# Will this change to a Trainium2 kernel pass its check?

The kernel runs 3 model parts in a row (retnet, t5enc, opt) on the 8 cores of one Trainium2 chip. It is written with Tile and Bass and kept as a source tree under src/, which a build step joins into one file. The check builds it, runs it in the instruction-level simulator with the race detector on, and compares the outputs with a reference. The source before the change passes.

## The change

~~~diff
--- a/src/common/partial.py
+++ b/src/common/partial.py
@@ -1,6 +1,6 @@
 from concourse import bass
 from src.common.evacuate import plus
-from src.common.names import CORES, P
+from src.common.names import ALU, CORES, P
 from src.common.tensor import product
 from src.common.views import rows
 PAIRS = CORES // 2
@@ -13,10 +13,10 @@
 def keep(nc, h, bank, own, q):
     cols = slice(h * P, (h + 1) * P)
     return plus(nc, own[:, cols], rows(owners(bank)[:, bass.ds(q, 1), :]), own[:, cols])
-def add_up(nc, out, own, received, counter=None):
+def add_up(nc, out, own, received, counter=None, engine=None):
     for x in range(PAIRS - 1):
         last = x == PAIRS - 2
-        inst = plus(nc, out if last else own, own, received[:, x])
+        inst = (engine or nc.vector).tensor_tensor(out if last else own, own, received[:, x], ALU.add)
         if counter:
             n = counter.step(inst)
             if not last:
--- a/src/common/peers.py
+++ b/src/common/peers.py
@@ -42,19 +42,11 @@
                 self.cc.remote_dma_fused(fused, local_sem=local)
             elif instead:
                 instead()
-    def arrived(self, key, masks, aps, hold=False):
-        inc = sum(m.bit_count() for m in masks)
-        return self.cc.wait_inc(self.slot(key), inc, acquire=aps, block_collective=hold)
+    def arrived(self, key, masks, aps):
+        return self.cc.wait_inc(self.slot(key), sum(m.bit_count() for m in masks), acquire=aps)
     def to_sibling(self, key, dst, src, sources=()):
         self.send(lambda rank: [(1, src, dst, key, ANY)], sources=sources)
         return self.arrived(key, [ANY], [dst])
-    def to_all(self, key, near, buf, src):
-        self.send(lambda rank: [(x, src, buf[:, rank], key, m) for x, m in SHARE.items()], sources=[src])
-        self.arrived(key, SHARE.values(), [buf])
-        mine = lambda rank: zip(range(rank % 2, CORES, 2), SHARE.values())
-        self.send(lambda rank: [(1, buf[:, r], buf[:, r], near, m) for r, m in mine(rank)], sources=[buf])
-    def arrived_at(self, near, buf, hold=False):
-        return self.arrived(near, SHARE.values(), [buf], hold)
     def to_parity(self, key, buf, src):
         self.send(lambda rank: [(x, src, buf[:, rank // 2], key, m) for x, m in SHARE.items()])
         return self.arrived(key, SHARE.values(), [buf])
--- a/src/retnet/ffn.py
+++ b/src/retnet/ffn.py
@@ -5,7 +5,7 @@
 from src.common.tensor import blocks, every, product, turn
 from src.common.views import rows
 from src.retnet.attn import turn_rows
-from src.retnet.config import CW, DV, EARLY, H, NE, NJ
+from src.retnet.config import CW, DV, EARLY, H, NB, NE, NJ
 def out_proj(L, b):
     L.o_ps[b] = L.bank([CW])
     product(L.nc, L.o_ps[b][:], [(L.mr[b][:, h, j, :], L.wo[:, h, j, :]) for h in range(H) for j in range(NE)])
@@ -44,7 +44,8 @@
         keep(nc, h, bank, L.x1[b], L.register(nc.vector, "pair"))
     L.ffn_block.swap(("part", b), ("read", b), L.part_in[b], out, slice(0, 2))
 def send_rows(L, b):
-    add_up(L.nc, L.y[:, b, :], L.x1[b][:], L.part_in[b][:].rearrange("p x h f -> p x (h f)"))
+    engine = L.nc.gpsimd if b >= NB - 2 else L.nc.vector
+    add_up(L.nc, L.y[:, b, :], L.x1[b][:], L.part_in[b][:].rearrange("p x h f -> p x (h f)"), engine=engine)
     L.rows.send(L.rows_block, ("rows", b), b, L.y[:, b, :], sent="sent")
     L.rows.arrive(L.rows_block, ("rows", b), b)
 
--- a/src/t5enc/config.py
+++ b/src/t5enc/config.py
@@ -15,7 +15,6 @@
 SSQ_GROUPS = ((0,), (1,), (2, 3), (4, 5))
 N_HID = 4
 LOCAL = 3
-LOCAL_ATTENTION = 3
 NEAR, NEAR_OF = 8192, "kqv"
 SN_O = 0
 PB_O = SN_O + N_SN * T * 4
@@ -32,7 +31,7 @@
     A8 M3 A9 N4 P10 Y3 P11 X1 M4 A10 A11 N5 O2 M5 F0.0 O3
 """
 FEED_FORWARD = """
-    F0.1 X2 F0.2 F0.3 X3 O4 O5 X4 F0.4 X5 w L0 G1 L1 G2 L2 D0 G3.0 L3 D1 W0 Z0 G4.1 z0 D2 n W1 Z1 G5.2 L4 W2
+    F0.1 X2 F0.2 F0.3 X3 O4 O5 X4 F0.4 X5 L0 G1 L1 G2 L2 D0 G3.0 L3 D1 W0 Z0 G4.1 z0 D2 n W1 Z1 G5.2 L4 W2
 """
 LEFT = 3, 4, 5
 def input_shard_spec():
--- a/src/t5enc/layer.py
+++ b/src/t5enc/layer.py
@@ -3,7 +3,7 @@
 from src.common.order import bind_all, run as run_order
 from src.common.program import Layer
 from src.t5enc.attn import attend, normalize, scores, softmax, transpose_mix, transpose_p
-from src.t5enc.config import ATTENTION, FEED_FORWARD, HAND_OVER, LEFT, LOCAL, LOCAL_ATTENTION, NF, NT, P, SSQ_GROUPS, START
+from src.t5enc.config import ATTENTION, FEED_FORWARD, HAND_OVER, LEFT, LOCAL, NF, NT, P, SSQ_GROUPS, START
 from src.t5enc.ffn import (
     add_rows, down, down_part, ffn_unit, ffn_up, hand_out, keep_own, residual_rows, send_hid, send_out, send_parts, store_out,
     take_residual,
@@ -39,7 +39,7 @@
         late_constants(self)
     def run(self, more):
         shared = [self.near[0][:], *(in_use(t) for t in self.near[1:]), *(t[:] for t in (*self.xy, *self.ssq))]
-        with self.exchange.block(4 * NT + len(SSQ_GROUPS), shared, local=LOCAL_ATTENTION) as self.block:
+        with self.exchange.block(2 * NT + len(SSQ_GROUPS), shared) as self.block:
             self.bank = self.banks["attention"]
             run_order(ATTENTION, self.attention_steps())
         self.register(self.nc.vector, "pair")
@@ -57,11 +57,11 @@
     def attention_steps(self):
         def mix(i):
             transpose_mix(self, i)
-            self.block.to_all(("mix", i), ("mix near", i), mix_view(self, i), self.mixt[i % 2][:])
+            self.block.gather(("mix", i), mix_view(self, i), self.mixt[i % 2][:])
             if i != 1:
                 arrive_mix(i)
         def arrive_mix(i, hold=False):
-            self.block.arrived_at(("mix near", i), mix_view(self, i), hold)
+            self.block.arrive(("mix", i), [mix_view(self, i)], hold)
         return {
             "M": mix, "H": lambda i: arrive_mix(i, hold=True),
             **bind_all(
@@ -95,5 +95,5 @@
             if k is not None:
                 send_out(self, k)
             send_hid(self, i)
-        return {"F": up, "G": unit, "w": lambda: self.block.finish(), **bind_all(self, D=down, E=(add_rows, send_out), W=store_out)}
+        return {"F": up, "G": unit, **bind_all(self, D=down, E=(add_rows, send_out), W=store_out)}
 
--- a/src/t5enc/wo.py
+++ b/src/t5enc/wo.py
@@ -33,8 +33,7 @@
     square(nc, by_m(L.sq[i % N_XY][:]), xy)
 def send_xy(L, i):
     nc = L.nc
-    L.block.to_all(("xy", i), ("xy near", i), xy_view(L, i), L.xyp[i % N_XY][:])
-    L.block.arrived_at(("xy near", i), xy_view(L, i))
+    L.block.share(("xy", i), xy_view(L, i), L.xyp[i % N_XY][:])
     sq, bank = L.sq[i % N_XY], L.bank()
     product(nc, bank[:, 0:1], [(sq[:, m * P:(m + 1) * P], L.ones[:, 0:1]) for m in range(2)])
     n = ssq_group(i)
~~~

## Review

Nothing has been printed yet beyond the change itself, which replaces to_all and arrived_at by gather, share and arrive, drops a local argument and a finish step, and moves some additions to gpsimd. Which files define or use gather, share, arrive, exchange, Peers and finish?

~~~text
$ grep -rnE 'def (gather|share|arrive|block|finish|swap|send)\b|\.(gather|share|arrive|finish|to_all|arrived_at|arrived)\(|Peers|Exchange|exchange|add_up|LOCAL' src
src/retnet/config.py:32:LOCAL = 3
src/retnet/startup.py:19:        start.loads.finish()
src/retnet/layer.py:1:from src.common.exchange import Block
src/retnet/layer.py:5:from src.retnet.config import EARLY, LOCAL, NB, NJ, ORDER_ATTN, ORDER_DOWN, ORDER_FFN, ORDER_LAST_MIX, P
src/retnet/layer.py:31:        with self.exchange.block(1, [self.xall[:]], ring=True) as block:
src/retnet/layer.py:33:            block.share("x_t", self.xall[:], self.xown[:])
src/retnet/layer.py:40:        with self.exchange.block(len(arrive), arrive, stream="mix") as self.mix_block:
src/retnet/layer.py:48:        with self.exchange.block(len(arrive) + NB, arrive, stream="ffn", local=LOCAL) as self.ffn_block:
src/retnet/layer.py:51:        with self.exchange.block(NB + 1, self.rows.blocks, stream="rows") as self.rows_block:
src/retnet/layer.py:58:        self.ffn_block.finish()
src/retnet/attn.py:2:from src.common.exchange import slots
src/retnet/attn.py:47:    L.mix_block.share(("mix", b), slots(L.mr[b][:]), rows(L.mixT[b][:]))
src/retnet/ffn.py:4:from src.common.partial import PAIRS, add_up, keep, owners, partial_product
src/retnet/ffn.py:23:    block.share(("x1", b), L.x1r[b][:], L.x1s[b][:])
src/retnet/ffn.py:47:    add_up(L.nc, L.y[:, b, :], L.x1[b][:], L.part_in[b][:].rearrange("p x h f -> p x (h f)"))
src/retnet/ffn.py:49:    L.rows.arrive(L.rows_block, ("rows", b), b)
src/schedule.py:48:        program.exchange.check()
src/common/handover.py:11:    def send(self, block, key, i, src, sent=None):
src/common/handover.py:13:        block.gather(key, self.slots(i), src, sent=sent)
src/common/handover.py:14:    def arrive(self, block, key, i, hold=False):
src/common/handover.py:15:        return block.arrive(key, [self.slots(i)], hold)
src/common/partial.py:16:def add_up(nc, out, own, received, counter=None):
src/common/peers.py:9:class Peers:
src/common/peers.py:29:    def finish(self):
src/common/peers.py:32:    def send(self, transfers, tracked=False, local=None, instead=None, sources=()):
src/common/peers.py:50:        return self.arrived(key, [ANY], [dst])
src/common/peers.py:53:        self.arrived(key, SHARE.values(), [buf])
src/common/peers.py:57:        return self.arrived(near, SHARE.values(), [buf], hold)
src/common/peers.py:60:        return self.arrived(key, SHARE.values(), [buf])
src/common/peers.py:61:    def swap(self, key, read, buf, src, part):
src/common/peers.py:65:        return self.arrived(key, SWAP.values(), [buf[:, :, part]])
src/common/peers.py:69:        arrived = lambda: self.arrived(key, [mask(x) for x in others], [dst[:, x] for x in others])
src/common/stream.py:64:    def finish(self):
src/common/exchange.py:4:from src.common.peers import Peers
src/common/exchange.py:12:class Exchange:
src/common/exchange.py:16:    def block(self, keys, shared, stream=None, ring=False, local=0):
src/common/exchange.py:24:class Block(Peers):
src/common/exchange.py:29:    def gather(self, key, dst, src, pattern=TO_ALL, sent=None, local=False):
src/common/exchange.py:36:    def arrive(self, key, aps, hold=False):
src/common/exchange.py:38:    def share(self, key, dst, src, sent=None):
(75 lines in all)
~~~

Gather, arrive, share and block are defined in src/common/exchange.py lines 16 to 38; the grep stopped at 40 of 75 lines, so uses in src/t5enc stay unlisted. How do those functions take semaphores, and what does Block add to Peers?

~~~text
$ cat -n src/common/exchange.py | sed -n '1,80p'
1	from contextlib import contextmanager
2	from src.common.names import GROUPS
3	from src.common.order import ANY_SYNC, drop_waits
4	from src.common.peers import Peers
5	RING = 78
6	TO_ALL = "R p f -> S p R f"
7	def slots(ap):
8	    names = " ".join("abcdef"[:len(ap.shape) - 2])
9	    return ap if len(ap.shape) == 3 else ap.rearrange(f"p r {names} -> p r ({names})")
10	def in_use(tile):
11	    return tile[:, tile.shape[1] - 1:]
12	class Exchange:
13	    def __init__(self, tc):
14	        self.tc, self.blocks = tc, []
15	    @contextmanager
16	    def block(self, keys, shared, stream=None, ring=False, local=0):
17	        n = RING if ring else keys + local
18	        with self.tc.collective(replica_groups=GROUPS, sems=n, shared_outs=shared, stream=stream) as cc:
19	            self.blocks.append(Block(self.tc, cc, cc.sems[n - keys:], cc.sems[:local]))
20	            yield self.blocks[-1]
21	    def check(self):
22	        for block in self.blocks:
23	            assert not block.owed, f"nothing waits for {[*block.owed]}"
24	class Block(Peers):
25	    def __init__(self, tc, cc, free, local):
26	        super().__init__(tc, cc, free, local)
27	        self.owed = {}
28	        self.sent = {}
29	    def gather(self, key, dst, src, pattern=TO_ALL, sent=None, local=False):
30	        counter = self.slot(sent) if sent else self.next_local(self.broadcast_inc) if local else None
31	        inc = self.cc.remote_dma_broadcast_einops(dst, src, remote_sem=self.slot(key), repeat=pattern, local_sem=counter)
32	        self.owed[key] = self.owed.get(key, 0) + inc
33	        self.sent.setdefault(key, []).append(self.cc.last_trigger)
34	        if sent:
35	            self.owed[sent] = self.owed.get(sent, 0) + self.broadcast_inc
36	    def arrive(self, key, aps, hold=False):
37	        return self.cc.wait_inc(self.slot(key), self.owed.pop(key), acquire=aps, block_collective=hold)
38	    def share(self, key, dst, src, sent=None):
39	        self.gather(key, dst, src, sent=sent)
40	        return self.arrive(key, [dst])
41	    def has_read(self, sent, sources):
42	        self.cc.wait_inc(self.slot(sent), self.owed.pop(sent), acquire_for_writing=sources, block_collective=True)
43	    def forget_ready(self, inst):
44	        for signal in self.cc.barrier_signals:
45	            self.tc.declare_no_dep(inst.ins, signal, query=ANY_SYNC, reason="the landing tile is still this core's")
46	    def forget_own_send(self, key, inst):
47	        drop_waits(self.tc, inst, self.sent[key], "the arrivals cover this core's own block")
~~~

In src/common/exchange.py gather passes local_sem None unless sent or local is given, so next_local is bypassed. Which lines of src/t5enc use self.block, L.block, ffn_block, mixt, xyp, near and the removed names?

~~~text
$ grep -rnE 'block\.|mixt|xyp|xy_view|mix_view|LOCAL_ATTENTION|to_all|arrived_at|ssq_group|L\.near|self\.near|in_use' src/t5enc
src/t5enc/config.py:18:LOCAL_ATTENTION = 3
src/t5enc/layer.py:2:from src.common.exchange import Block, in_use
src/t5enc/layer.py:6:from src.t5enc.config import ATTENTION, FEED_FORWARD, HAND_OVER, LEFT, LOCAL, LOCAL_ATTENTION, NF, NT, P, SSQ_GROUPS, START
src/t5enc/layer.py:16:    ffn_columns, ffn_row, ffn_stats, mix_view, project_o, residual_t, send_xy,
src/t5enc/layer.py:41:        shared = [self.near[0][:], *(in_use(t) for t in self.near[1:]), *(t[:] for t in (*self.xy, *self.ssq))]
src/t5enc/layer.py:42:        with self.exchange.block(4 * NT + len(SSQ_GROUPS), shared, local=LOCAL_ATTENTION) as self.block:
src/t5enc/layer.py:47:        shared = [*(t[:] for t in (*self.hid_near, *self.part_in)), *(in_use(t) for t in (self.pass_a, self.pass_b))]
src/t5enc/layer.py:53:            self.ffn_block.finish()
src/t5enc/layer.py:60:            self.block.to_all(("mix", i), ("mix near", i), mix_view(self, i), self.mixt[i % 2][:])
src/t5enc/layer.py:64:            self.block.arrived_at(("mix near", i), mix_view(self, i), hold)
src/t5enc/layer.py:98:        return {"F": up, "G": unit, "w": lambda: self.block.finish(), **bind_all(self, D=down, E=(add_rows, send_out), W=store_out)}
src/t5enc/attn.py:44:    copy(L.nc, L.mixt[i % 2][:], view)
src/t5enc/plan.py:11:    L.near, L.xt = a.strip("t5enc.near").tiles("near", 3, [NEAR // 2]), a.whole("t5enc.x_t", [KT_D, T])
src/t5enc/plan.py:12:    L.w_qkv = [cut(L.near[NEAR_OF.index(n)], 0, [KT_D, DC]) for n in "qkv"]
src/t5enc/plan.py:37:    L.mixq, L.mixt = s.tiles("mixq", 2, [DC]), s.tiles("mixt", 2, [2 * P])
src/t5enc/plan.py:38:    L.xyp, L.sq = s.tiles("xyp", N_XY, [2 * P]), s.tiles("sq", N_XY, [2 * P])
src/t5enc/ffn.py:8:from src.t5enc.wo import ffn_columns, ssq_group, xy_view
src/t5enc/ffn.py:12:    xy = xy_view(L, i)
src/t5enc/ffn.py:42:        done.at(mul, 3, L.ssq[ssq_group(i + 1)], L.sst[(i + 1) % 2])
src/t5enc/ffn.py:68:    L.ffn_block.to_sibling(("hid", i), L.hid_near[i][:], src, sources=[src])
src/t5enc/ffn.py:94:    L.ffn_block.swap(("part", i), ("read", i), L.part_in[i], L.part_out[i % 2], slice(0, 2))
src/t5enc/loads.py:9:    for tile, n in zip(L.near, NEAR_OF, strict=True):
src/t5enc/wo.py:8:def mix_view(L, i):
src/t5enc/wo.py:9:    return cut(L.near[i // 2], i % 2 * 4096, [8, 2 * P])
src/t5enc/wo.py:10:def xy_view(L, i):
src/t5enc/wo.py:12:def ssq_group(i):
src/t5enc/wo.py:15:    n = ssq_group(i)
src/t5enc/wo.py:23:    nc, bank, mix = L.nc, L.bank(), mix_view(L, i)
src/t5enc/wo.py:31:        out = L.xyp[i % N_XY][:, m * P:(m + 1) * P]
src/t5enc/wo.py:36:    L.block.to_all(("xy", i), ("xy near", i), xy_view(L, i), L.xyp[i % N_XY][:])
src/t5enc/wo.py:37:    L.block.arrived_at(("xy near", i), xy_view(L, i))
src/t5enc/wo.py:40:    n = ssq_group(i)
src/t5enc/wo.py:46:        L.block.gather(("ssq", n), landing[0:P:32], rows[0:P:32, :], pattern="R q c -> S q R c")
src/t5enc/wo.py:47:        L.block.arrive(("ssq", n), [L.ssq[n][:]])
src/t5enc/qkv.py:17:        L.block.forget_ready(last)
~~~

The source of gather, share and arrive is known from src/common/exchange.py, while their library side has not been printed. Where in lib/concourse are the broadcast, the collective, its semaphores and wait_inc defined?

~~~text
$ grep -rnE 'def (remote_dma_broadcast_einops|remote_dma_fused|wait_inc|collective|remote_dma_broadcast_local_sem_inc|last_trigger|barrier_signals)\b|block_collective|acquire_for_writing' lib/concourse
(library or docs, not printed)
~~~

The keys used with self.block in src/t5enc are those of mix, xy and ssq, and the last grep pointed to tile.py line 727 for wait_inc and line 2266 for the collective. What orders a source's later writer after a send, and what do open sends do at the end?

~~~text
$ cat -n lib/concourse/tile.py | sed -n '600,679p'
(library or docs, not printed)
~~~

The grep pointed to tile.py lines 727 to 806 for wait_inc and its block_collective flag. Which engine executes a wait, held or not held?

~~~text
$ cat -n lib/concourse/tile.py | sed -n '727,806p'
(library or docs, not printed)
~~~

The change edits src/t5enc/config.py, where the step orders stand beside the layout of near. In what order do the mix, H and X steps and the feed-forward steps run, and what is NT?

~~~text
$ cat -n src/t5enc/config.py | sed -n '1,60p'
1	from src.common.names import CORES, D, EVERY, OWN, P
2	T, FF = 768, 5120
3	NT = T // P
4	HEADS, DH = 4, 64
5	DC = OWN
6	FC = FF // CORES
7	KT_D = D // P
8	NF = FC // P
9	RMS_EPS = 1e-6
10	NB = 2 * T - 1
11	STRIP = T + (NT - 1) * P
12	N_SN, N_PB, N_PT = 2, 4, 8
13	N_XY = 3
14	N_WIDE = 3
15	SSQ_GROUPS = ((0,), (1,), (2, 3), (4, 5))
16	N_HID = 4
17	LOCAL = 3
18	LOCAL_ATTENTION = 3
19	NEAR, NEAR_OF = 8192, "kqv"
20	SN_O = 0
21	PB_O = SN_O + N_SN * T * 4
22	PT_O = 0
23	JUNK_O = 0
24	START = """
25	    T0 r4 U0 T1 U1 K0 r5 T2 R0 K1 E0 R1 U2 E1 T3 K2 R2 E2 U3 T4 K3 R3 U4 E3 K4 R4 E4 Q0 T5 U5 K5 V0 R5 E5
26	"""
27	ATTENTION = """
28	    Q2 S0 Q1 S1 V5 P0 S2 V1 P1 V4 S3 V3 P2 S4 V2 P3 S5 A0 Q3 A1 N0 P4 M0 A2 P5 S6 Q4 S7 A3 N1
29	    Q5 P6 M1 S8 A4 Y0 P7 A5 S9 N2 O0 P8 A6 X0 S10 H1 A7 M2 N3 P9 S11 O1
30	"""
31	HAND_OVER = """
32	    A8 M3 A9 N4 P10 Y3 P11 X1 M4 A10 A11 N5 O2 M5 F0.0 O3
33	"""
34	FEED_FORWARD = """
35	    F0.1 X2 F0.2 F0.3 X3 O4 O5 X4 F0.4 X5 w L0 G1 L1 G2 L2 D0 G3.0 L3 D1 W0 Z0 G4.1 z0 D2 n W1 Z1 G5.2 L4 W2
36	"""
37	LEFT = 3, 4, 5
38	def input_shard_spec():
39	    by_column = dict.fromkeys(("w_q", "w_k", "w_v", "w_o", "w_gate", "w_up"), (None, EVERY))
40	    return {**by_column, "w_down": (("core_a", "core_b"), None), "pos_bias": (EVERY, None), "g_m": (EVERY,)}
~~~

tile.py showed that a send without a local slot is tracked by a completion semaphore, so mixt and xyp stay guarded there, and config.py showed H1 between M1 and M2. Open hazards: near overwritten early, Pool blocked by the additions. The orders r4 and r5 in START suggest that the RetNet's last rows run inside the T5 start, and src/schedule.py line 48 calls exchange.check. In what order does src/schedule.py run the layers?

~~~text
$ cat -n src/schedule.py | sed -n '1,80p'
1	from contextlib import ExitStack
2	from src.common.handover import Rows
3	from src.common.names import D, OWN
4	from src.common.order import bind_all
5	from src.common.program import Program
6	from src.opt.layer import Opt
7	from src.opt.start import first_chunk, row_factors, standard_rows
8	from src.retnet.layer import Retnet
9	from src.t5enc.layer import T5Encoder
10	BLOCKS = 6
11	OPT_BLOCKS = 3
12	UNDER_RETNET = ("w_k",), ("w_q", "g_a"), ("w_v", "bias")
13	UNDER_T5ENC = (
14	    ("first_gb", "bias", "vrow", "own_gb"), ("k.0", "q.0"), ("v.0", "o.0"),
15	    ("up.0.0.00", "up.0.0.02", "up.0.0.04", "up.0.0.06"), ("up.0", "down.0.0.00"),
16	)
17	def run_all(tc, ins, outs):
18	    with ExitStack() as stack:
19	        program = Program(tc, ins, stack.enter_context)
20	        arena, stream = program.arena, program.stream
21	        rows_a = [t[:] for t in arena.strip("retnet+t5enc.rows").tiles("rows", BLOCKS, [D])]
22	        own_a = arena.whole("retnet+t5enc.own", [BLOCKS, OWN])
23	        passed = [arena.landing(f"t5enc+opt.pass_{half}", [BLOCKS // 2 * D]) for half in "ab"]
24	        rows_b = [tile[:, i * D:(i + 1) * D] for tile in passed for i in range(BLOCKS // 2)]
25	        to_t5enc = Rows(program, outs[0], rows_a, wide=BLOCKS)
26	        to_opt = Rows(program, outs[1], rows_b, wide=OPT_BLOCKS)
27	        retnet = Retnet(program, outs[0], to_t5enc, own_a)
28	        t5enc = T5Encoder(program, outs[1], rows_a, own_a, to_opt, passed)
29	        opt = Opt(program, outs[2], rows_b[:OPT_BLOCKS], passed[0])
30	        def ahead(layer, groups, under):
31	            return {"L": lambda n: [stream.start_all(f"{layer}.{name}", under.made) for name in groups[n]]}
32	        with tc.manual_schedule():
33	            retnet.start()
34	            program.rank(tc.nc.vector)
35	            under_retnet = ahead("t5enc", UNDER_RETNET, retnet)
36	            retnet.attention(under_retnet)
37	            retnet.feed_forward(under_retnet)
38	            program.rank(tc.nc.scalar)
39	            t5enc.start(retnet.last_rows)
40	            retnet.all_sent()
41	            for i in range(BLOCKS):
42	                to_t5enc.store(i)
43	            stream.start_all("t5enc.")
44	            norm = {**bind_all(opt, Z=row_factors, z=standard_rows), "n": lambda: first_chunk(opt, t5enc.bank)}
45	            t5enc.run({**ahead("opt", UNDER_T5ENC, t5enc), **norm})
46	            opt.run(t5enc.left())
47	        stream.check()
48	        program.exchange.check()
~~~

The earlier grep showed src/retnet/config.py line 32 holding LOCAL, and the RetNet layer takes NB and the orders from that file. What is NB, and where do D and R stand in ORDER_DOWN?

~~~text
$ cat -n src/retnet/config.py | sed -n '1,75p'
1	from src.common.names import CORES, EVERY, OWN, P
2	T, H, DK, DV = 768, 8, 256, 512
3	NB = T // P
4	CW = OWN
5	NJ = CW // P
6	NE = DV // P
7	EPS_RMS = 1e-6
8	EPS_LN = 1e-5
9	EARLY = (0, 1)
10	FIRST = (0, 1, 2)
11	LATER = NB - len(FIRST)
12	LATER_W = LATER * (NJ * P + 2)
13	GR = 4
14	GRANULES = CORES * NJ // GR
15	WARM = 4, 1
16	ORDER_START = """
17	x0.0 x0.1 w1 g0.0 g0.1 v0.0 v0.1 x0.2 g1.0 g1.1 g0.2 v0.2 g1.2 v1.0 v1.1 x1.0 v1.2 x1.1
18	g2.0 x1.2 g2.1 v2.0 v2.1 g2.2 v2.2 g3.0 g3.1 v3.0 x2.0 v3.1 x2.1 g3.2 x2.2 v3.2
19	g4.0 g4.1 g4.2 v4.0 v4.1 v4.2 g5.0 g5.1 x3.0 g5.2 v5.0 x3.1 v5.1 x3.2 v5.2
20	g6.0 own g6.1 g6.2 t3 v6.0 t4 v6.1 t5 v6.2 g7.0 r0 g7.1 g7.2 v7.0 r1 v7.1 v7.2
21	"""
22	ORDER_ATTN = """
23	W0 V0 G0 V1 G1 V2 G2 rope0 qa1 qb1 s0 fade0 qc1 pv0 ln0 qd1 rope1 gate0
24	qa2 qb2 qc2 M0 s1 fade1 qd2 pv1 ln1 rope2 gate1 qk3 T1 s2 fade2 f0 rope3
25	v3 V3 pv2 ln2 gate2 m1 s3 fade3 g3 G3 M2 pv3 ln3 gate3
26	qa4 qb4 qc4 M3 qd4 rope4 v4 V4 s4 fade4 g4 G4 pv4 ln4
27	qk5 gate4 M4 rope5 O0 L0 v5 V5 X0 O1 L1 s5 fade5 g5 G5 X1
28	"""
29	ORDER_LAST_MIX = "pv5 ln5 o2 gate5 r2 T5"
30	ORDER_FFN = "O3 X2 U0 X3 O4 H0 U1 X4 O5 t1 X5 h1"
31	ORDER_DOWN = "U2 L2 U3 H2 U4 H3 U5 H4 D0 H5 D1 R0 D2 R1 D3 R2 D4 R3 D5"
32	LOCAL = 3
33	def input_shard_spec():
34	    by_column = dict.fromkeys(("w_q", "w_k", "w_v", "w_g", "w_o", "w_up"), (None, EVERY))
35	    return {**by_column, "w_down": (("core_a", "core_b"), None), "g_m": (EVERY,), "log_decay": (EVERY,)}
~~~

src/schedule.py line 32 opens tc.manual_schedule and runs RetNet, T5 and OPT in that order, and ORDER_DOWN traces D5 before the r4 and r5 of START. The grep of src/t5enc pointed to src/t5enc/qkv.py line 17, where forget_ready declares a product independent of the ready signal. Which product is that, and does its weight lie in near where M2 or M4 lands?

~~~text
$ cat -n src/t5enc/qkv.py | sed -n '1,45p'
1	from src.common.evacuate import times_row
2	from src.common.names import ALU, P
3	from src.common.tensor import product
4	from src.common.views import backwards
5	from src.t5enc.config import DC, DH, HEADS, KT_D
6	def project_qk(L, which, i):
7	    bank, w = L.bank(), L.w_qkv[which]
8	    for m in range(2):
9	        pairs = [(w[:, k, m * P:(m + 1) * P], L.xt[:, k, i * P:(i + 1) * P]) for k in range(KT_D)]
10	        last = product(L.nc, bank[:, m * P:(m + 1) * P], pairs)
11	    L.made = [last]
12	    if which == 0:
13	        still_read(L, last)
14	    return bank
15	def still_read(L, last):
16	    if L.block:
17	        L.block.forget_ready(last)
18	def project_q(L, i):
19	    scale_qk(L, 0, i, project_qk(L, 0, i))
20	def scale_qk(L, which, i, bank):
21	    nc = L.nc
22	    out = (L.qt, L.kt)[which][:, :, i * P:(i + 1) * P]
23	    ps, rb = bank[:, 0:2 * P], L.rb[:, i * P:(i + 1) * P]
24	    if which == 0:
25	        ps, rb = ps.rearrange("p (m t) -> p m t", m=2), rb.unsqueeze(1).broadcast_to([P, 2, P])
26	        nc.vector.scalar_tensor_tensor(out, backwards(ps), 0.125, backwards(rb), ALU.mult, ALU.mult)
27	    else:
28	        times_row(nc, out, ps, rb)
29	def project_v(L, b):
30	    bank = L.bank()
31	    still_read(L, product(L.nc, bank[:, 0:DC], [(L.xt[:, k, b * P:(b + 1) * P], L.w_qkv[2][:, k, :]) for k in range(KT_D)]))
32	    L.nc.vector.tensor_scalar(
33	        L.v[:, b, :, 0:DH], bank[:, 0:DC].rearrange("p (h d) -> p h d", h=HEADS), L.rstd[:, b:b + 1], None, ALU.mult)
~~~

qkv.py lines 7 to 17 and 31 drop the products' own ready wait for w_q in near[1] and w_v in near[2], and forget_ready's reason says that the landing tile is still this core's, so something other than the ready signal has to keep M2 and M4 off them on peers, and H1 stands ahead of both. Does transpose_mix in src/t5enc/attn.py run on the tensor engine behind Q5?

~~~text
$ cat -n src/t5enc/attn.py | sed -n '24,50p'
24	    for hh in range(2):
25	        n, view = 2 * u + hh, L.pt_bank[hh][:].bitcast(BF16)
26	        turn(L.nc, view, in_a_row(exp_tile(L, n), NT), L.consts.ident)
27	        copy(L.nc, turned_tile(L, n), view[:, 0:T], act=hh == 1)
28	def attend(L, u):
29	    i, hp = divmod(u, 2)
30	    for hh in range(2):
31	        h, pt = 2 * hp + hh, turned_tile(L, 2 * u + hh)
32	        out = L.o_bank[:, h * (DH + 1):(h + 1) * (DH + 1)]
33	        product(L.nc, out, [(pt[:, b * P:(b + 1) * P], L.v[:, b, h, :]) for b in range(NT)])
34	def normalize(L, i):
35	    nc = L.nc
36	    o = L.o_bank[:, 0:HEADS * (DH + 1)].rearrange("p (h d) -> p h d", h=HEADS)
37	    rinv = L.rinv[:, i, :]
38	    nc.vector.reciprocal(rinv.unsqueeze(2), o[:, :, DH:DH + 1])
39	    out = L.mixq[i % 2][:].rearrange("p (h d) -> p h d", h=HEADS)
40	    nc.vector.tensor_tensor(out, o[:, :, 0:DH], rinv.unsqueeze(2).broadcast_to([P, HEADS, DH]), ALU.mult)
41	def transpose_mix(L, i):
42	    view = L.bank()[:].bitcast(BF16)[:, 0:2 * P]
43	    turn(L.nc, view, every(L.mixq[i % 2], 2), L.flip)
44	    copy(L.nc, L.mixt[i % 2][:], view)
~~~

transpose_mix calls turn in attn.py line 43. On which engine do turn and product run, which lines in src already compute on gpsimd with mixed types, and does a nearby one feed a send?

~~~text
$ grep -rnE 'gpsimd|def turn\b|def product\b|nc\.tensor|ENG\.Pool' src
src/retnet/stats.py:9:    nc.gpsimd.memset(L.ones[:], 1.0)
src/retnet/stats.py:11:    nc.gpsimd.iota(L.gap[:], pattern=[[1, T]], base=0, channel_multiplier=-1, allow_small_or_imprecise_dtypes=True)
src/retnet/stats.py:12:    nc.gpsimd.tensor_scalar_max(L.gap[:], L.gap[:], 0.0)
src/retnet/startup.py:23:        L.nc.gpsimd.wait_ge(*L.milestones[n])
src/retnet/startup.py:26:        self.L, self.nc, self.tensor = L, L.nc, L.nc.tensor
src/retnet/startup.py:42:        L.rank(nc.gpsimd)
src/retnet/startup.py:43:        self.loads.wait(nc.gpsimd, OWN_AFTER)
src/retnet/startup.py:102:                one = nc.tensor.matmul(out[:, 0, k:k + 1], row, col, start=True, stop=True)
src/retnet/startup.py:124:                self.last = self.nc.tensor.matmul(
src/retnet/attn.py:32:    nc.gpsimd.tensor_tensor(out=shift[:], in0=negm[:], in1=rstd[:], op=ALU.mult)
src/retnet/loads.py:13:    return [_first(L, n, q) for names, q in ((ON_SP, "sync"), (ON_ACT, "scalar"), (ON_POOL, "gpsimd")) for n in names.split()]
src/retnet/loads.py:26:    mine = lambda: bass.ds(L.rank(L.nc.gpsimd) * CW, CW)
src/common/norm.py:7:    nc.gpsimd.tensor_tensor(out=out, in0=x, in1=neghalf, op=ALU.pow)
src/common/section.py:26:        self.moved.wait(self.nc.tensor, self.last(k))
src/common/section.py:35:    def turn(self, key, srcs, move, k=None):
src/common/section.py:38:        self.moved.wait(self.nc.tensor, self.at[key])
src/common/peers.py:14:        self.broadcast_inc = tc.nc.gpsimd.remote_dma_broadcast_local_sem_inc
src/common/peers.py:35:        for arm in self.tc.SwitchCoreId([ENG.Pool], n=ARMS):
src/common/stream.py:2:RINGS = {"sync": 8, "scalar": 3, "gpsimd": 2}
src/common/tensor.py:2:def product(nc, out, pairs, first=True, last=True, side_by_side=False):
src/common/tensor.py:8:        inst = nc.tensor.matmul(out, lhs, rhs, **how)
src/common/tensor.py:12:        nc.tensor.matmul(bank[:], zeros[:, 0:P], zeros[:], start=True, stop=True)
src/common/tensor.py:13:def turn(nc, out, srcs, ident):
src/common/tensor.py:16:        last = nc.tensor.transpose(out[0:m, i * n:(i + 1) * n], src, ident[0:n, 0:n])
src/common/constants.py:3:    nc.gpsimd.memset(tile[:], 0.0)
src/common/constants.py:4:    nc.gpsimd.affine_select(
src/common/constants.py:9:    nc.gpsimd.affine_select(
src/common/constants.py:21:        nc.gpsimd.memset(self.neghalf[:], -0.5)
src/opt/layer.py:107:            self.nc.gpsimd.memset(stats[:], 0.0)
src/opt/start.py:16:    L.nc.gpsimd.tensor_scalar(out=rstd[:], in0=mv[:, 1:2], scalar1=1.0, scalar2=EPS, op0=ALU.mult, op1=ALU.add)
src/opt/start.py:27:    L.nc.gpsimd.memset(L.mask[:], 0.0)
src/opt/start.py:40:            nc.gpsimd.memset(L.stat[c][:], 0.0)
src/opt/start.py:54:            nc.tensor.transpose(ps[:], L.vrow[group][:], L.consts.ident[:n, :n])
src/t5enc/start.py:16:        L.nc.gpsimd.memset(ssq[:], 0.0)
src/t5enc/start.py:33:    pool = L.nc.gpsimd
src/t5enc/wo.py:53:    total = fold(L.nc.gpsimd, parts, lambda n: L.ssq2[:, 8 * i + n:8 * i + 2 * n])
~~~

The last lines showed turn issuing nc.tensor.transpose, and gpsimd tensor_tensor already used in src/retnet/attn.py line 32 and src/common/norm.py line 7, though no Pool addition feeding a send and no mixed-type one was visible. The turn in transpose_mix is thus on the tensor engine. How Tile orders a Pool write ahead of a Pool broadcast, and descriptor room, stay unread. Does the changed kernel pass?

## Verdict

1. Mix and xy sends become one broadcast to all cores instead of a parity hop and a sibling hop; the RetNet additions for rows 4 and 5 move to gpsimd.
2. Sources: gather now passes local_sem None for mixt and xyp, and tile.py lines 632 to 636 give such a send a tracked completion, so later writers wait and the finish step w is not needed.
3. Landing in near: qkv.py lines 12 to 17 and 31 drop the ready wait for w_q in near[1] and w_v in near[2]. H1 executes on Pool ahead of M2 and M4 and now counts M1 from every core. M1 stands behind Q5 and V2 in ATTENTION, and its transpose is on the tensor engine like those products, so peers are done reading. This weighs most and comes out safe.
4. Slots: keys are 6 mix, 6 xy and 4 ssq, 16, equal to 2*NT + 4.
5. Pool order: D5 is traced before r4 and r5, so each part's send is traced before the Pool addition that waits for it.
6. Open: Tile's order of a Pool write before a Pool broadcast, mixed types on gpsimd, and descriptor room were not read; likely harmless.

Forecast: passes.

## The check

~~~text
tile_stack_retnet_t5enc_opt.py: 51 modules, 2533 lines
Relative error of output 0 in the simulator: 4.563e-03
Relative error of output 1 in the simulator: 6.472e-03
Relative error of output 2 in the simulator: 8.104e-03
1 passed
~~~

## What the pass rests on

The check passed with relative errors up to 8.104e-03, but a pass does not show why. The wait that weighed most is H1's executing one at src/t5enc/layer.py line 66, ahead of M2. Does the race detector object when that wait stops executing and M2 may leave before the peers' M1 has arrived?

H1 executes on Pool and holds M2 until M1 from every core has arrived. A peer's M1 transpose stands behind its Q5 on the tensor engine, so H1 proves that w_q in near[1] was read; forget_ready at qkv.py line 17 declares the last product of Q5 independent of the ready signal. M0 stands ahead of Q4 and Q5 in ATTENTION, so its arrival proves nothing of them. Without H1 executing, M2's remote write to near[1] is unordered with a peer's Q5 read, likely a race.

~~~diff
--- a/src/t5enc/layer.py
+++ b/src/t5enc/layer.py
@@ -63,7 +63,7 @@
         def arrive_mix(i, hold=False):
             self.block.arrive(("mix", i), [mix_view(self, i)], hold)
         return {
-            "M": mix, "H": lambda i: arrive_mix(i, hold=True),
+            "M": mix, "H": lambda i: arrive_mix(i, hold=False),
             **bind_all(
                 self, S=(scores, softmax), P=transpose_p, A=attend, N=normalize, Y=residual_t, V=project_v, Q=project_q,
                 O=project_o, X=send_xy,
~~~

Data race: the run likely stops with RaceCondition between a peer's M2 broadcast write into near[1] and the tensor engine's reads of w_q in Q4 or Q5; the build should succeed.

~~~text
tile_stack_retnet_t5enc_opt.py: 51 modules, 2533 lines
E   concourse.bass_interp.WorkerRaceCondition: Worker process crashed during simulation: 2 (exit code 1), 3 (exit code 1), 4 (exit code 1), 5 (exit code 1), 6 (exit code 1), 7 (exit code 1), 8 (exit code 1)
E   Worker 2 raised bass_rust.RaceCondition: Multi-core race on t5enc_near1_206: prior op issued by core 1, current op issued by core 4 (detected on core 1)
E   WRITE(t5enc_near1_206) without proper synchronization with prior op READ(t5enc_near1_206) which is core 1 PE instruction #3514, but this WRITE is only synchronized with core 1 PE instructions through #3353.
E   Prior Instruction I-54320 :  PE Ldweights in=[dt.bfloat16@t5enc_near1_206_set+1024:[[4096, 128], [1, 128]]] tile_size=(128, 128) tile_position=(0, 0)  layer=timed_kernel
E   Current Instruction I-9617 :  PL RemoteDMABroadcastHostgenTriggerAnt wait:S[DVE_88]>=238 out=[dt.bfloat16@t5enc_near1_206_set:[[4096, 128], [1, 2048]]] in=[dt.bfloat16@t5enc_mixt0_241_set:[[256, 128], [1, 256]]] contiguous_bytes=512 remote_sem=163 remote_sem_name=collective_44_88 local_sem_update=SyncUpdate(sync_type='semaphore', id=203, ant_name='DMAHOSTGEN2_88', update_mode='sem-add-imm', update_value=16, update_reg=None) src_stride_d=0 src_stride_i=262144 src_stride_j=0 dst_stride_s=512 dst_stride_i=262144 dst_stride_j=0 dim_i=128 dim_j=1 dst_shared=False cce=0 cce_dtype=0 replica_group_size=8 port_peer_only=False  layer=timed_kernel
E   Prior READ AP: PhysicalAccessPattern(ap=[[4096, 128], [1, 128]], offset=1024, dtype=dt.bfloat16, dynamic_ap_info=None, memref='t5enc_near1_206', memsetref='t5enc_near1_206_set', shape_register=None, bass_ap=None)
E   Current WRITE AP: PhysicalAccessPattern(ap=[[4096, 128], [1, 256]], offset=1024, dtype=dt.bfloat16, dynamic_ap_info=None, memref='t5enc_near1_206', memsetref='t5enc_near1_206_set', shape_register=None, bass_ap=None)
E   Shadow view of prior READ:742
E   Shadow view of current WRITE:1912
E   Prior Instruction Traceback:
E     File "test_sim_stack_retnet_t5enc_opt.py", line 1161, in test_tile_stack_retnet_t5enc_opt
E       _rtest()
E     File "test_sim_stack_retnet_t5enc_opt.py", line 867, in test_tile_stack_retnet_t5enc_opt
E       _ret = tile_stack_retnet_t5enc_opt_kernel(tc, ins, outs)
E     File "src/main.py:9, in tile_stack_retnet_t5enc_opt_kernel
E       schedule__run_all(tc, ins, outs)
E     File "src/schedule.py:45, in schedule__run_all
E       t5enc.run({**ahead("opt", schedule__UNDER_T5ENC, t5enc), **norm})
E     File "src/t5enc/layer.py:44, in run
E       common_order__run(t5enc_config__ATTENTION, self.attention_steps())
E     File "src/common/order.py:7, in common_order__run
E       steps[name](*(int(n) for n in word[len(name):].split(".") if n))
E     File "src/common/order.py:11, in step
E       function(L, *numbers, **arguments)
E     File "src/t5enc/qkv.py:19, in t5enc_qkv__project_q
E       t5enc_qkv__scale_qk(L, 0, i, t5enc_qkv__project_qk(L, 0, i))
E     File "src/t5enc/qkv.py:10, in t5enc_qkv__project_qk
E       last = common_tensor__product(L.nc, bank[:, m * common_names__P:(m + 1) * common_names__P], pairs)
E     File "src/common/tensor.py:8, in common_tensor__product
E       inst = nc.tensor.matmul(out, lhs, rhs, **how)
E   Current Instruction Traceback:
E     File "test_sim_stack_retnet_t5enc_opt.py", line 1161, in test_tile_stack_retnet_t5enc_opt
E       _rtest()
E     File "test_sim_stack_retnet_t5enc_opt.py", line 867, in test_tile_stack_retnet_t5enc_opt
E       _ret = tile_stack_retnet_t5enc_opt_kernel(tc, ins, outs)
E     File "src/main.py:9, in tile_stack_retnet_t5enc_opt_kernel
E       schedule__run_all(tc, ins, outs)
E     File "src/schedule.py:45, in schedule__run_all
E       t5enc.run({**ahead("opt", schedule__UNDER_T5ENC, t5enc), **norm})
E     File "src/t5enc/layer.py:44, in run
...
E       trigger = self.tc.nc.gpsimd.remote_dma_broadcast_einops(
E     File "concourse/bass.py", line 830, in remote_dma_broadcast_einops
E   (The other workers' errors are in this exception's `raised`, and on stderr.)
1 failed
~~~

## Why

M2 lands in near[1], which holds w_q, read by the Q steps of ATTENTION. In the changed kernel H1 calls wait_inc for M1's arrivals from all cores with block_collective=True; by its docstring in lib/concourse/tile.py, such a wait on a collective's own slot executes on Pool, and this collective's later sends, here M2, are not issued before the count. M1's transpose follows Q5 on the tensor engine. With hold=False in src/t5enc/layer.py the run stopped with RaceCondition: core 4's broadcast from mixt0 wrote near1 unordered with core 1's PE read in project_q. The runs do not isolate mixt and xyp, M4's landing in near[2], the slots or the gpsimd additions. In these runs the kernel passed with H1's wait executing between M1 and M2, and raced on near[1] when it did not execute.

Read before the verdict: src/common/exchange.py:1-80, lib/concourse/tile.py:600-679, lib/concourse/tile.py:727-806, src/t5enc/config.py:1-60, src/schedule.py:1-80, src/retnet/config.py:1-75, src/t5enc/qkv.py:1-45, src/t5enc/attn.py:24-50.
